# Will this change to a Trainium2 kernel pass its check?

The kernel runs 3 model parts in a row (sana, mpt1b, qwenmoe) on the 8 cores of one Trainium2 chip. It is written with Tile and Bass and kept as a source tree under src/, which a build step joins into one file. The check builds it, runs it in the instruction-level simulator with the race detector on, and compares the outputs with a reference. The source before the change passes.

## The change

~~~diff
--- a/src/common/consts.py
+++ b/src/common/consts.py
@@ -34,7 +34,7 @@
         pairs.append((rows[at + full:at + full + 1, 0:rest], vec[full * P:][None, :]))
         spots.append((name, at, full + 1))
         at += full + 1
-    kit.stream.load(rows, [], pairs)
+    kit.stream.load(rows, pairs, queue=kit.nc.scalar)
     cols = kit.mem.place("block_cols", [P, at], F32)
     for name, first, n in spots:
         kit.live[name] = cols[:, first:first + n]
--- a/src/mpt1b/loads.py
+++ b/src/mpt1b/loads.py
@@ -10,15 +10,15 @@
     live, ins = kit.live, kit.ins
     live["wqkv_m"] = w = kit.mem.place("wqkv_m", [P, 3, cfg.STEPS, cfg.OWN], BF16)
     kit.stream.load(w, [(w[:, j].rearrange("p (c j) n -> p c (j n)", j=2), pairs_of(ins[f"mpt1b_w_{x}"])) for j, x in enumerate("qkv")])
-def projection(kit):
+def projection(kit, after):
     kit.live["wo_m"] = wo = kit.mem.place("wo_m", [P, cfg.STEPS, cfg.OWN], BF16)
-    kit.stream.load(wo, [(wo[:], steps_of(kit.ins["mpt1b_w_o"]))])
-def mlp_up(kit, after):
+    kit.stream.load(wo, [(wo[:], steps_of(kit.ins["mpt1b_w_o"]))], after=after)
+def mlp_up(kit):
     kit.live["wup_m"] = {}
     src = pairs_of(kit.ins["mpt1b_w_up"])
     for c in range(0, 8, 2):
         up = kit.mem.place("wup_m", [P, 4, cfg.HIDDEN], BF16)
-        kit.stream.load(up, [(up[:].rearrange("p (c j) n -> p c (j n)", j=2), src[:, c:c + 2, :])], after=after, short=True)
+        kit.stream.load(up, [(up[:].rearrange("p (c j) n -> p c (j n)", j=2), src[:, c:c + 2, :])], short=True)
         kit.live["wup_m"] |= {2 * c + s: up[:, s, :] for s in range(4)}
 def mlp_down(kit):
     kit.live["wdn_m"] = {}
--- a/src/mpt1b/order.py
+++ b/src/mpt1b/order.py
@@ -35,18 +35,20 @@
         mlp.normalize(kit, 1)
         mlp.statistics(kit, 2)
         mlp.normalize(kit, 2)
-def products(kit, shared, load, send, later):
+def products(kit, shared, send, later, fill):
     live, mem = kit.live, kit.mem
     live |= {"hid_m": {}, "hidT_m": {}}
     live["recv_m"] = {i: mem.place("recv_m", [P, 8, cfg.OWN], BF16) for i in range(cfg.TILES)}
     live["y1"] = kit.nc.dram_tensor("y1_all", [cfg.TILES * P, cfg.WIDTH], BF16)
     with kit.exchange.block("out", [*(x[:] for x in live["recv_m"].values()), live["y1"][:, :], *shared], 11):
-        load(kit, mlp.up(kit, 0, 0))
+        mlp.up(kit, 0, 0)
         mlp.up(kit, 0, 1)
         mlp.turn(kit, 0, 0)
         mlp.up(kit, 1, 0)
         mlp.turn(kit, 0, 1)
+        fill(kit, range(0, 4))
         mlp.down(kit, 0)
+        fill(kit, range(4, 8))
         mlp.up(kit, 1, 1)
         mlp.turn(kit, 1, 0)
         send(kit, 0)
--- a/src/qwenmoe/loads.py
+++ b/src/qwenmoe/loads.py
@@ -3,13 +3,13 @@
 from src.qwenmoe import config as cfg
 def columns(ins):
     return [("g_a_q", ins["qwenmoe_g_a"], cfg.STEPS)]
-def projections(kit, after):
+def projections(kit):
     live, mem, ins = kit.live, kit.mem, kit.ins
     live["wqkv_q"] = w = mem.place("wqkv_q", [P, 3, cfg.STEPS, cfg.OWN], BF16)
     live["brow_q"] = b = mem.place("brow_q", [1, 3 * cfg.OWN], BF16)
     live["turn_q"] = t = mem.place("turn_q", [cfg.SEQS, 2, 64], BF16)
     n = cfg.OWN
-    kit.stream.load(w, [(w[:, j], ins[f"qwenmoe_w_{x}"].rearrange("(p t) n -> p t n", p=P)) for j, x in enumerate("qkv")], after=after)
+    kit.stream.load(w, [(w[:, j], ins[f"qwenmoe_w_{x}"].rearrange("(p t) n -> p t n", p=P)) for j, x in enumerate("qkv")])
     kit.stream.load(b, [], [(b[:, j * n:(j + 1) * n], ins[f"qwenmoe_b_{x}"][None, :]) for j, x in enumerate("qkv")])
     kit.stream.load(t, [], [(t[:, j, :], ins[f"qwenmoe_{x}"][:, :].to_broadcast([cfg.SEQS, 64])) for j, x in enumerate(("cos", "sin"))])
     live["diag_q"] = d = mem.place("diag_q", [P, cfg.PAIRS, cfg.PAIRS], BF16)
--- a/src/qwenmoe/plan.py
+++ b/src/qwenmoe/plan.py
@@ -1,6 +1,6 @@
 SPANS = {
     "wqkv_q": ("outer", 0, 24576, 1), "diag_q": ("outer", 24576, 2048, 1), "brow_q": ("outer", 26624, 1536, 1), "turn_q": ("outer", 28160, 256, 1),
-    "v_q": ("proj", 0, 8192, 2), "kT_q": ("acts", 36864, 16448, 1), "k_q": ("early", 0, 8192, 2), "wo_q": ("up", 0, 8192, 1),
+    "v_q": ("proj", 0, 8192, 2), "kT_q": ("acts", 36864, 16448, 1), "k_q": ("proj", 0, 8192, 2), "wo_q": ("up", 0, 8192, 1),
     "parts_q": ("proj", 28672, 4096, 1), "x_q": ("acts", 8192, 4096, 1), "pick": ("const", 1504, 32, 1),
     "h_q": ("turn", 0, 4096, 1), "y2_q": ("turn", 4096, 4096, 1), "hT_q": ("turn", 8192, 512, 1), "vrow_q": ("turn", 8704, 512, 1),
     "turned_q": ("turn", 9216, 1024, 1), "turn_a": ("turn", 10240, 1024, 1), "turn_b": ("turn", 11264, 1024, 1),
--- a/src/sana/loads.py
+++ b/src/sana/loads.py
@@ -20,6 +20,8 @@
         kit.live[name] = cols[:, k, :]
     kit.stream.load(raw, [], pairs)
     return lambda: kit.nc.vector.tensor_copy(out=cols[:], in_=raw[:])
+def begin(kit):
+    kit.live |= {"x": {}, "wkv": {}, "wq": {}}
 def row_load(kit, i, queue=None):
     kit.live["x"][i] = x = kit.mem.place("x_s", [P, cfg.WIDTH], BF16)
     kit.stream.load(x, [(x[:], kit.ins["sana_x"][i * P:(i + 1) * P, :])], queue=queue)
@@ -33,10 +35,6 @@
     if last:
         out += [(dst[0:64, b - a, :], w[b * P:cfg.WIDTH, cols]), (dst[64:65, b - a, :], bias[None, cols])]
     return out
-def first_rows(kit):
-    kit.live |= {"x": {}, "wkv": {}, "wq": {}}
-    row_load(kit, 0, kit.nc.scalar)
-    row_load(kit, 1, kit.nc.scalar)
 def keys_values(kit):
     live, mem = kit.live, kit.mem
     for c, chunk in enumerate(CHUNKS):
--- a/src/sana/order.py
+++ b/src/sana/order.py
@@ -2,9 +2,11 @@
 from src.common.kit import ACT, BF16, F32, P
 from src.sana import config as cfg, heads, ln_in, loads, mlp
 def first_half(kit, next_load):
-    loads.first_rows(kit)
+    loads.begin(kit)
+    loads.row_load(kit, 0, kit.nc.scalar)
     consts.identity(kit)
     turn_columns = consts.block_columns(kit, loads.first_columns(kit.ins))
+    loads.row_load(kit, 1, kit.nc.scalar)
     loads.keys_values(kit)
     consts.build(kit)
     evac.load_table(kit, ACT.Gelu_apprx_tanh)
@@ -12,21 +14,22 @@
     heads.begin(kit)
     ln_in.stats(kit, 0, range(5))
     ln_in.finish(kit, 0)
-    turn_columns()
     for i in range(cfg.TILES):
         more = i + 1 < cfg.TILES
         if more:
             ln_in.stats(kit, i + 1, range(0, 2))
         ln_in.apply(kit, i)
+        if i == 0:
+            turn_columns()
         ln_in.turn(kit, i)
         if more:
             ln_in.stats(kit, i + 1, range(2, 5))
             ln_in.finish(kit, i + 1)
-        if i == 0:
+        if i == 1:
             loads.queries(kit)
+        if i == 2:
             loads.residuals(kit)
             loads.mix_share(kit)
-        if i == 1:
             own_columns = loads.own_columns(kit, ("g_m", "b_m"))
             loads.row_share(kit, "wup", "sana_w_mup", "sana_b_mup")
             loads.row_share(kit, "wdn", "sana_w_mdown", "sana_b_mdown")
@@ -43,7 +46,7 @@
     live["stat"] = {i: mem.place("stat_all", [P, 8, 6], F32) for i in cfg.ORDER}
     mlp.add_ones(kit, live["h2_all"])
     return [live["mix_all"][:], live["h2_all"][:], *(x[:] for x in live["stat"].values())]
-def mixes(kit, fill):
+def mixes(kit):
     a, b, c, d = cfg.ORDER
     heads.keys_values_out(kit, cfg.TILES - 1)
     with kit.exchange.block("mix", buffers(kit), 12):
@@ -57,12 +60,11 @@
             (heads.mix, b), (heads.turn_queries, c), (heads.queries, d), (heads.send_mix, b),
             (heads.mix, c), (heads.turn_queries, d), (heads.send_mix, c), (heads.mix, d), (heads.send_mix, d),
             (mlp.project, a), (mlp.project, b), (mlp.statistics, a), (mlp.project, c), (mlp.normalize, a), (mlp.statistics, b),
-            (fill[0], range(0, 2)),
-            (mlp.project, d), (mlp.normalize, b), (mlp.up, a), (mlp.statistics, c), (mlp.normalize, c), (fill[0], range(2, 4)),
+            (mlp.project, d), (mlp.normalize, b), (mlp.up, a), (mlp.statistics, c), (mlp.normalize, c),
             (mlp.up, b), (mlp.statistics, d), (mlp.normalize, d),
         ):
             stage(kit, i)
-def products(kit, next_shared, next_rows, fill):
+def products(kit, next_shared, next_rows):
     live, mem = kit.live, kit.mem
     live["hid_all"] = hid = mem.place("hidall_s", [P, cfg.TILES, cfg.STEPS, P], BF16)
     a, b, c, d = cfg.ORDER
@@ -73,7 +75,7 @@
             (mlp.down_start, a), (mlp.up_out, d), (mlp.down, a),
             (mlp.down_start, b), (mlp.down, b), (next_rows[0], a),
             (mlp.down_start, c), (mlp.down, c), (next_rows[1], a), (next_rows[0], b),
-            (mlp.down_start, d), (mlp.down, d), (next_rows[1], b), (next_rows[0], c), (fill[0], range(4, 8)), (next_rows[1], c),
+            (mlp.down_start, d), (mlp.down, d), (next_rows[1], b), (next_rows[0], c), (next_rows[1], c),
         ):
             stage(kit, i)
 
--- a/src/schedule.py
+++ b/src/schedule.py
@@ -9,29 +9,25 @@
     with kit.tc.manual_schedule(engines=ENGINES):
         stages(kit)
 def stages(kit):
-    sana.first_half(kit, early_weights)
+    sana.first_half(kit, mpt_loads.attention)
     columns = consts.columns(kit, mpt_loads.columns(kit.ins) + qwen_loads.columns(kit.ins)), mpt_loads.slopes(kit)
+    sana.mixes(kit)
+    sana.products(kit, mpt_attention.begin(kit), (mpt_attention.statistics, mpt_attention.normalize))
     for finish in columns:
         finish()
-    keys = (qwen_loads.turn_keys,)
-    qwen_loads.cached(kit, "k")
-    sana.mixes(kit, keys)
-    sana.products(kit, mpt_attention.begin(kit), (mpt_attention.statistics, mpt_attention.normalize), keys)
-    mpt_loads.mlp_up(kit, kit.live["turned"])
+    mpt_loads.projection(kit, kit.live["turned"])
+    mpt_loads.mlp_up(kit)
     mpt_loads.mlp_down(kit)
     mpt.attention(kit)
     shared = qwen.begin(kit)
     kit.live["y0"] = y0 = kit.nc.dram_tensor("y0_all", [sana_config.ROWS, sana_config.WIDTH], BF16)
-    mpt.products(kit, [*shared, y0[:, :]], qwen_weights, send_y0, [qwen.ln_in, qwen.qkv, first_output, qwen.attend, qwen.project])
-def early_weights(kit):
-    mpt_loads.attention(kit)
-    mpt_loads.projection(kit)
-def qwen_weights(kit, after):
-    qwen_loads.projections(kit, after)
-    qwen_loads.cached(kit, "v")
+    qwen_loads.cached(kit, "k")
+    qwen_loads.projections(kit)
+    mpt.products(kit, [*shared, y0[:, :]], send_y0, [qwen.ln_in, qwen.qkv, first_output, qwen.attend, qwen.project], qwen_loads.turn_keys)
 def send_y0(kit, i):
     sana_mlp.send_y0(kit, i)
 def first_output(kit):
+    qwen_loads.cached(kit, "v")
     qwen_loads.output(kit)
     for i in range(sana_config.TILES):
         sana_mlp.store(kit, i)
~~~

## Review

The change moves loads between queues and phases and moves k_q from the early region to the proj region. What shapes do the pairs have in the loader that the change moves from Pool to the scalar queue?

~~~text
$ cat -n src/common/consts.py | sed -n '1,44p'
1	from concourse.masks import make_identity
2	from src.common import transpose
3	from src.common.kit import ALU, BF16, F32, P
4	def identity(kit):
5	    kit.live["ident"] = ident = kit.mem.place("ident", [P, P], BF16)
6	    make_identity(kit.nc, ident[:])
7	    kit.live["power"] = power = kit.mem.place("power", [P, 1], F32)
8	    kit.nc.gpsimd.memset(power[:], -0.5)
9	def build(kit):
10	    nc, live = kit.nc, kit.live
11	    live["ones"] = ones = kit.mem.place("ones", [P, P], BF16)
12	    nc.gpsimd.memset(ones[:], 1.0)
13	    live["mask"] = mask = kit.mem.place("mask", [P, P], BF16)
14	    nc.gpsimd.memset(mask[:], 0.0)
15	    for b in range(4):
16	        nc.gpsimd.memset(mask[32 * b:32 * b + 32, 32 * b:32 * b + 32], 1.0)
17	def columns(kit, vectors):
18	    width = sum(n for _, _, n in vectors)
19	    raw, cols = kit.mem.place("cols_raw", [P, width], BF16), kit.mem.place("cols", [P, width], F32)
20	    pairs, at = [], 0
21	    for name, vec, n in vectors:
22	        pairs.append((raw[:, at:at + n], vec.rearrange("(p n) -> p n", n=n)))
23	        kit.live[name] = cols[:, at:at + n]
24	        at += n
25	    kit.stream.load(raw, [], pairs)
26	    return lambda: kit.nc.vector.tensor_copy(out=cols[:], in_=raw[:])
27	def block_columns(kit, vectors):
28	    rows = kit.mem.place("rows", [P, P], BF16)
29	    kit.nc.gpsimd.memset(rows[:], 0.0)
30	    pairs, spots, at = [], [], 0
31	    for name, vec in vectors:
32	        full, rest = vec.shape[0] // P, vec.shape[0] % P
33	        pairs.append((rows[at:at + full, :], vec[0:full * P].rearrange("(r c) -> r c", c=P)))
34	        pairs.append((rows[at + full:at + full + 1, 0:rest], vec[full * P:][None, :]))
35	        spots.append((name, at, full + 1))
36	        at += full + 1
37	    kit.stream.load(rows, [], pairs)
38	    cols = kit.mem.place("block_cols", [P, at], F32)
39	    for name, first, n in spots:
40	        kit.live[name] = cols[:, first:first + n]
41	    def turn():
42	        bank = transpose.blocks(kit, [rows[:]])
43	        kit.nc.vector.tensor_copy(out=cols[:], in_=bank[:, 0, 0:at])
44	    return turn
~~~

In what order does src/schedule.py before the change issue the loads and stages, and on which engines?

~~~text
$ cat -n src/schedule.py | sed -n '1,37p'
1	from concourse import mybir
2	from src.common import consts
3	from src.common.kit import BF16
4	from src.mpt1b import attention as mpt_attention, loads as mpt_loads, order as mpt
5	from src.qwenmoe import attention as qwen, loads as qwen_loads
6	from src.sana import config as sana_config, mlp as sana_mlp, order as sana
7	ENGINES = {getattr(mybir.EngineType, x) for x in ("PE", "Activation", "DVE", "Pool", "SP")}
8	def run(kit):
9	    with kit.tc.manual_schedule(engines=ENGINES):
10	        stages(kit)
11	def stages(kit):
12	    sana.first_half(kit, early_weights)
13	    columns = consts.columns(kit, mpt_loads.columns(kit.ins) + qwen_loads.columns(kit.ins)), mpt_loads.slopes(kit)
14	    for finish in columns:
15	        finish()
16	    keys = (qwen_loads.turn_keys,)
17	    qwen_loads.cached(kit, "k")
18	    sana.mixes(kit, keys)
19	    sana.products(kit, mpt_attention.begin(kit), (mpt_attention.statistics, mpt_attention.normalize), keys)
20	    mpt_loads.mlp_up(kit, kit.live["turned"])
21	    mpt_loads.mlp_down(kit)
22	    mpt.attention(kit)
23	    shared = qwen.begin(kit)
24	    kit.live["y0"] = y0 = kit.nc.dram_tensor("y0_all", [sana_config.ROWS, sana_config.WIDTH], BF16)
25	    mpt.products(kit, [*shared, y0[:, :]], qwen_weights, send_y0, [qwen.ln_in, qwen.qkv, first_output, qwen.attend, qwen.project])
26	def early_weights(kit):
27	    mpt_loads.attention(kit)
28	    mpt_loads.projection(kit)
29	def qwen_weights(kit, after):
30	    qwen_loads.projections(kit, after)
31	    qwen_loads.cached(kit, "v")
32	def send_y0(kit, i):
33	    sana_mlp.send_y0(kit, i)
34	def first_output(kit):
35	    qwen_loads.output(kit)
36	    for i in range(sana_config.TILES):
37	        sana_mlp.store(kit, i)
~~~

Which order do the stages of src/sana/order.py carry before the change?

~~~text
$ cat -n src/sana/order.py | sed -n '1,78p'
1	from src.common import consts, evac
2	from src.common.kit import ACT, BF16, F32, P
3	from src.sana import config as cfg, heads, ln_in, loads, mlp
4	def first_half(kit, next_load):
5	    loads.first_rows(kit)
6	    consts.identity(kit)
7	    turn_columns = consts.block_columns(kit, loads.first_columns(kit.ins))
8	    loads.keys_values(kit)
9	    consts.build(kit)
10	    evac.load_table(kit, ACT.Gelu_apprx_tanh)
11	    ln_in.begin(kit)
12	    heads.begin(kit)
13	    ln_in.stats(kit, 0, range(5))
14	    ln_in.finish(kit, 0)
15	    turn_columns()
16	    for i in range(cfg.TILES):
17	        more = i + 1 < cfg.TILES
18	        if more:
19	            ln_in.stats(kit, i + 1, range(0, 2))
20	        ln_in.apply(kit, i)
21	        ln_in.turn(kit, i)
22	        if more:
23	            ln_in.stats(kit, i + 1, range(2, 5))
24	            ln_in.finish(kit, i + 1)
25	        if i == 0:
26	            loads.queries(kit)
27	            loads.residuals(kit)
28	            loads.mix_share(kit)
29	        if i == 1:
30	            own_columns = loads.own_columns(kit, ("g_m", "b_m"))
31	            loads.row_share(kit, "wup", "sana_w_mup", "sana_b_mup")
32	            loads.row_share(kit, "wdn", "sana_w_mdown", "sana_b_mdown")
33	            next_load(kit)
34	        if i > 0:
35	            heads.keys_values_out(kit, i - 1)
36	        heads.keys_values(kit, i)
37	    own_columns()
38	def buffers(kit):
39	    live, mem = kit.live, kit.mem
40	    live |= {"x1": {}, "hid": {}, "ln2": {}, "y0_own": {}}
41	    live["mix_all"] = mem.place("mixall_s", [P, cfg.TILES, cfg.STEPS, P], BF16)
42	    live["h2_all"] = mem.place("h2all_s", [P, cfg.TILES, cfg.STEPS, P], BF16)
43	    live["stat"] = {i: mem.place("stat_all", [P, 8, 6], F32) for i in cfg.ORDER}
44	    mlp.add_ones(kit, live["h2_all"])
45	    return [live["mix_all"][:], live["h2_all"][:], *(x[:] for x in live["stat"].values())]
46	def mixes(kit, fill):
47	    a, b, c, d = cfg.ORDER
48	    heads.keys_values_out(kit, cfg.TILES - 1)
49	    with kit.exchange.block("mix", buffers(kit), 12):
50	        heads.queries(kit, a)
51	        heads.states(kit)
52	        heads.turn_queries(kit, a)
53	        heads.queries(kit, b)
54	        mlp.residual(kit)
55	        for stage, i in (
56	            (heads.mix, a), (heads.turn_queries, b), (heads.queries, c), (heads.send_mix, a),
57	            (heads.mix, b), (heads.turn_queries, c), (heads.queries, d), (heads.send_mix, b),
58	            (heads.mix, c), (heads.turn_queries, d), (heads.send_mix, c), (heads.mix, d), (heads.send_mix, d),
59	            (mlp.project, a), (mlp.project, b), (mlp.statistics, a), (mlp.project, c), (mlp.normalize, a), (mlp.statistics, b),
60	            (fill[0], range(0, 2)),
61	            (mlp.project, d), (mlp.normalize, b), (mlp.up, a), (mlp.statistics, c), (mlp.normalize, c), (fill[0], range(2, 4)),
62	            (mlp.up, b), (mlp.statistics, d), (mlp.normalize, d),
63	        ):
64	            stage(kit, i)
65	def products(kit, next_shared, next_rows, fill):
66	    live, mem = kit.live, kit.mem
67	    live["hid_all"] = hid = mem.place("hidall_s", [P, cfg.TILES, cfg.STEPS, P], BF16)
68	    a, b, c, d = cfg.ORDER
69	    with kit.exchange.block("hid", [hid[:], *next_shared], 10):
70	        mlp.add_ones(kit, hid)
71	        for stage, i in (
72	            (mlp.up_out, a), (mlp.up, c), (mlp.up_out, b), (mlp.up, d), (mlp.up_out, c),
73	            (mlp.down_start, a), (mlp.up_out, d), (mlp.down, a),
74	            (mlp.down_start, b), (mlp.down, b), (next_rows[0], a),
75	            (mlp.down_start, c), (mlp.down, c), (next_rows[1], a), (next_rows[0], b),
76	            (mlp.down_start, d), (mlp.down, d), (next_rows[1], b), (next_rows[0], c), (fill[0], range(4, 8)), (next_rows[1], c),
77	        ):
78	            stage(kit, i)
~~~

Which offsets in the regions outer, proj, up, early and turn do the tiles of the qwenmoe plan take, beside the k_q line that the change moves?

~~~text
$ cat -n src/qwenmoe/plan.py | sed -n '1,9p'
1	SPANS = {
2	    "wqkv_q": ("outer", 0, 24576, 1), "diag_q": ("outer", 24576, 2048, 1), "brow_q": ("outer", 26624, 1536, 1), "turn_q": ("outer", 28160, 256, 1),
3	    "v_q": ("proj", 0, 8192, 2), "kT_q": ("acts", 36864, 16448, 1), "k_q": ("early", 0, 8192, 2), "wo_q": ("up", 0, 8192, 1),
4	    "parts_q": ("proj", 28672, 4096, 1), "x_q": ("acts", 8192, 4096, 1), "pick": ("const", 1504, 32, 1),
5	    "h_q": ("turn", 0, 4096, 1), "y2_q": ("turn", 4096, 4096, 1), "hT_q": ("turn", 8192, 512, 1), "vrow_q": ("turn", 8704, 512, 1),
6	    "turned_q": ("turn", 9216, 1024, 1), "turn_a": ("turn", 10240, 1024, 1), "turn_b": ("turn", 11264, 1024, 1),
7	    "vT_q": ("turn", 12288, 128, 1), "pT_q": ("turn", 12416, 128, 1), "own_q": ("turn", 12544, 64, 1), "new_q": ("turn", 12608, 128, 1),
8	    "mixT_q": ("const", 1600, 64, 1), "qe_q": ("turn", 8192, 514, 1), "qp_q": ("turn", 8736, 514, 1), "part_q": ("turn", 0, 4096, 1),
9	}
~~~

Which tiles of mpt1b lie in proj, up, early, outer and acts, where the moved loads write?

~~~text
$ cat -n src/mpt1b/plan.py | sed -n '1,10p'
1	SPANS = {
2	    "wqkv_m": ("proj", 0, 24576, 1), "wo_m": ("proj", 24576, 8192, 1), "wdn_m": ("early", 0, 8192, 4), "wup_m": ("up", 0, 8192, 4),
3	    "slope": ("const", 1440, 8, 1), "slope_raw": ("const", 1472, 4, 1),
4	    "kT_m": ("outer", 10112, 1536, 1), "v_m": ("outer", 11648, 1536, 1), "qk_m": ("outer", 13184, 1024, 2),
5	    "qT_m": ("outer", 15232, 512, 2), "mixed_m": ("outer", 16256, 512, 2),
6	    "s_m": ("outer", 20224, 1536, 2), "soft_e": ("outer", 23296, 768, 2), "soft_p": ("outer", 24832, 768, 2), "pT_m": ("outer", 26368, 768, 2),
7	    "gap": ("outer", 27904, 1536, 1),
8	    "hT_m": ("early", 18432, 12288, 1), "mixall_m": ("acts", 0, 12288, 1), "h2all_m": ("acts", 12288, 12288, 1), "alibi": ("acts", 55296, 3072, 1),
9	    "hid_m": ("acts", 24576, 2048, 2), "hidT_m": ("acts", 28672, 2048, 3), "part_m": ("acts", 0, 4096, 2), "recv_m": ("proj", 16384, 4096, 3),
10	}
~~~

The change removes the after argument of the qwenmoe projection load and calls it earlier than before. What do turn_keys and cached in src/qwenmoe/loads.py read, write and place?

~~~text
$ cat -n src/qwenmoe/loads.py | sed -n '1,35p'
1	from src.common import evac, transpose
2	from src.common.kit import BF16, P
3	from src.qwenmoe import config as cfg
4	def columns(ins):
5	    return [("g_a_q", ins["qwenmoe_g_a"], cfg.STEPS)]
6	def projections(kit, after):
7	    live, mem, ins = kit.live, kit.mem, kit.ins
8	    live["wqkv_q"] = w = mem.place("wqkv_q", [P, 3, cfg.STEPS, cfg.OWN], BF16)
9	    live["brow_q"] = b = mem.place("brow_q", [1, 3 * cfg.OWN], BF16)
10	    live["turn_q"] = t = mem.place("turn_q", [cfg.SEQS, 2, 64], BF16)
11	    n = cfg.OWN
12	    kit.stream.load(w, [(w[:, j], ins[f"qwenmoe_w_{x}"].rearrange("(p t) n -> p t n", p=P)) for j, x in enumerate("qkv")], after=after)
13	    kit.stream.load(b, [], [(b[:, j * n:(j + 1) * n], ins[f"qwenmoe_b_{x}"][None, :]) for j, x in enumerate("qkv")])
14	    kit.stream.load(t, [], [(t[:, j, :], ins[f"qwenmoe_{x}"][:, :].to_broadcast([cfg.SEQS, 64])) for j, x in enumerate(("cos", "sin"))])
15	    live["diag_q"] = d = mem.place("diag_q", [P, cfg.PAIRS, cfg.PAIRS], BF16)
16	    kit.nc.gpsimd.memset(d[:], 0.0)
17	def cached(kit, name):
18	    live, src = kit.live, kit.ins[f"qwenmoe_{name}_past"]
19	    live[f"{name}_q"] = {}
20	    for h in range(cfg.HEADS):
21	        tile = kit.mem.place(f"{name}_q", [P, cfg.SEQS, 2, P], BF16)
22	        kit.stream.load(tile, [(tile[:].rearrange("p b t e -> p b (t e)"), src[:, h].rearrange("b (p t) e -> p b (t e)", t=2))])
23	        live[f"{name}_q"] |= {h * cfg.SEQS + b: tile[:, b] for b in range(cfg.SEQS)}
24	def turn_keys(kit, groups):
25	    if groups[0] == 0:
26	        kit.live["kT_q"] = kit.mem.place("kT_q", [P, cfg.PAIRS, cfg.PAST + 1], BF16)
27	    keys, kT = kit.live["k_q"], kit.live["kT_q"]
28	    for g in groups:
29	        bank = transpose.blocks(kit, [keys[j][:, t, :] for j in range(4 * g, 4 * g + 4) for t in (0, 1)], "keys")
30	        evac.copy(kit, kT[:, 4 * g:4 * g + 4, 0:cfg.PAST].rearrange("p j (t s) -> p j t s", t=2),
31	                  bank[:].rearrange("p (j t) s -> p j t s", t=2), "act" if g % 2 else "dve")
32	def output(kit):
33	    live, mem = kit.live, kit.mem
34	    live["wo_q"] = wo = mem.place("wo_q", [P, cfg.HEADS, cfg.WIDTH], BF16)
35	    kit.stream.load(wo, [(wo[:], kit.ins["qwenmoe_w_o"].rearrange("(h p) n -> p h n", p=P))])
~~~

The change moves the fill stages into products of src/mpt1b/order.py. What stands before and after those places in the order?

~~~text
$ cat -n src/mpt1b/order.py | sed -n '1,73p'
1	from src.common import evac
2	from src.common.kit import ACT, BF16, F32, P
3	from src.mpt1b import attention as att, config as cfg, mlp
4	HALF = range(0, 8), range(8, 16)
5	def attention(kit):
6	    live, mem = kit.live, kit.mem
7	    live["mix_m"] = mix = mem.place("mixall_m", [P, cfg.TILES, cfg.STEPS, P], BF16)
8	    live["h2_m"] = h2 = mem.place("h2all_m", [P, cfg.TILES, cfg.STEPS, P], BF16)
9	    live["stat_m"] = {i: mem.place("stat_all", [P, 8, 6], F32) for i in range(cfg.TILES)}
10	    live |= {"x1_m": {}, "ln2_m": {}}
11	    with kit.exchange.block("mpt", [mix[:], h2[:], *(x[:] for x in live["stat_m"].values())], 9):
12	        evac.load_table(kit, ACT.Exp)
13	        att.biases(kit)
14	        att.qkv(kit, 0)
15	        att.turn_qk(kit, 0)
16	        att.qkv(kit, 1, HALF[0])
17	        att.scores(kit, 0)
18	        att.qkv(kit, 1, HALF[1])
19	        att.turn_qk(kit, 1)
20	        att.values(kit, 0)
21	        att.qkv(kit, 2, HALF[0])
22	        att.scores(kit, 1)
23	        att.qkv(kit, 2, HALF[1])
24	        att.turn_qk(kit, 2)
25	        att.values(kit, 1)
26	        att.scores(kit, 2)
27	        mlp.project(kit, 0)
28	        att.values(kit, 2)
29	        mlp.project(kit, 1)
30	        evac.load_table(kit, ACT.Gelu_apprx_tanh)
31	        mlp.statistics(kit, 0)
32	        mlp.project(kit, 2)
33	        mlp.normalize(kit, 0)
34	        mlp.statistics(kit, 1)
35	        mlp.normalize(kit, 1)
36	        mlp.statistics(kit, 2)
37	        mlp.normalize(kit, 2)
38	def products(kit, shared, load, send, later):
39	    live, mem = kit.live, kit.mem
40	    live |= {"hid_m": {}, "hidT_m": {}}
41	    live["recv_m"] = {i: mem.place("recv_m", [P, 8, cfg.OWN], BF16) for i in range(cfg.TILES)}
42	    live["y1"] = kit.nc.dram_tensor("y1_all", [cfg.TILES * P, cfg.WIDTH], BF16)
43	    with kit.exchange.block("out", [*(x[:] for x in live["recv_m"].values()), live["y1"][:, :], *shared], 11):
44	        load(kit, mlp.up(kit, 0, 0))
45	        mlp.up(kit, 0, 1)
46	        mlp.turn(kit, 0, 0)
47	        mlp.up(kit, 1, 0)
48	        mlp.turn(kit, 0, 1)
49	        mlp.down(kit, 0)
50	        mlp.up(kit, 1, 1)
51	        mlp.turn(kit, 1, 0)
52	        send(kit, 0)
53	        mlp.finish(kit, 0)
54	        send(kit, 1)
55	        mlp.up(kit, 2, 0)
56	        mlp.turn(kit, 1, 1)
57	        later[0](kit)
58	        mlp.down(kit, 1)
59	        later[1](kit)
60	        mlp.up(kit, 2, 1)
61	        mlp.turn(kit, 2, 0)
62	        send(kit, 2)
63	        mlp.finish(kit, 1)
64	        send(kit, 3)
65	        later[2](kit)
66	        mlp.turn(kit, 2, 1)
67	        mlp.down(kit, 2)
68	        later[3](kit)
69	        mlp.store(kit, 0)
70	        mlp.store(kit, 1)
71	        mlp.finish(kit, 2)
72	        mlp.store(kit, 2)
73	        later[4](kit)
~~~

The lines of the two plans, with the change, put k_q and v_q in proj below recv_m. The columns are now finished after sana.products, which runs the mpt1b normalize stages. Does normalize in src/mpt1b/attention.py read g_a_m?

~~~text
$ cat -n src/mpt1b/attention.py | sed -n '1,70p'
1	from src.common import evac, matmul, norm, rows, softmax, transpose
2	from src.common.kit import ALU, BF16, F32, P
3	from src.mpt1b import config as cfg
4	N = cfg.OWN
5	def biases(kit):
6	    nc, mem, live = kit.nc, kit.mem, kit.live
7	    n = cfg.TILES * P
8	    gap = mem.place("gap", [P, n], F32)
9	    nc.gpsimd.iota(gap[:], pattern=[[-1, n]], base=n - P, channel_multiplier=1, allow_small_or_imprecise_dtypes=True)
10	    live["alibi"] = alibi = mem.place("alibi", [P, cfg.HEADS, n], F32)
11	    for h in range(cfg.HEADS):
12	        nc.vector.tensor_scalar(alibi[:, h, :], gap[:], live["slope"][:, h:h + 1], None, op0=ALU.mult)
13	        nc.gpsimd.affine_select(out=alibi[:, h, :], in_=alibi[:, h, :], pattern=[[-1, n]], compare_op=ALU.is_ge,
14	                                fill=cfg.MASKED, base=n - P, channel_multiplier=1)
15	def begin(kit):
16	    live, mem = kit.live, kit.mem
17	    live["hT_m"] = hT = mem.place("hT_m", [P, cfg.TILES, cfg.STEPS, P], BF16)
18	    live["stat_y0"] = {i + cfg.FIRST: mem.place("stat_all", [P, 8, 6], F32) for i in range(cfg.TILES)}
19	    live["kT_m"] = mem.place("kT_m", [P, cfg.HEADS, cfg.TILES * P], BF16)
20	    live["v_m"] = mem.place("v_m", [P, cfg.TILES, N], BF16)
21	    live |= {"qk_m": {}, "qT_m": {}, "p_m": {}, "ab_m": {}, "ln1_m": {}}
22	    return [hT[:], *(x[:] for x in live["stat_y0"].values())]
23	def statistics(kit, row_tile):
24	    kit.live["ln1_m"][row_tile] = norm.finish(kit, kit.live["stat_y0"][row_tile][:], cfg.EPS)
25	def normalize(kit, row_tile):
26	    live = kit.live
27	    h = rows.normalized(kit, live["y0_own"][row_tile][:, 0:N], live["ln1_m"][row_tile])
28	    rows.turn_and_send(kit, h[:], live["hT_m"][:, row_tile - cfg.FIRST], "tr2", live["g_a_m"], pairs=True)
29	def qkv(kit, i, part=range(cfg.STEPS)):
30	    live, mem, nc = kit.live, kit.mem, kit.nc
31	    hT, w = live["hT_m"], live["wqkv_m"]
32	    if part[0] == 0:
33	        live["ab_m"][i] = mem.bank("ab", [P, 2 * N]), mem.bank("c", [P, N])
34	    ab, c = live["ab_m"][i]
35	    for s in part:
36	        edge = dict(start=s == 0, stop=s == cfg.STEPS - 1)
37	        nc.tensor.matmul(ab[:], lhsT=hT[:, i, s, :], rhs=w[:, 0:2, s, :], **edge)
38	        nc.tensor.matmul(c[:], lhsT=hT[:, i, s, :], rhs=w[:, 2, s, :], **edge)
39	    if part[-1] == cfg.STEPS - 1:
40	        live["qk_m"][i] = qk = mem.place("qk_m", [P, 2 * N], BF16)
41	        evac.copy(kit, qk[:], ab[:], "dve")
42	        evac.copy(kit, live["v_m"][:, i, :], c[:], "act")
43	def turn_qk(kit, i):
44	    live = kit.live
45	    bank = transpose.blocks(kit, [live["qk_m"][i][:, b * P:(b + 1) * P] for b in range(4)], "tr2")
46	    live["qT_m"][i] = qT = kit.mem.place("qT_m", [P, cfg.HEADS, P], BF16)
47	    evac.copy(kit, qT[:], bank[:, 0:2, :], "act")
48	    evac.copy(kit, live["kT_m"][:, :, i * P:(i + 1) * P], bank[:, 2:4, :], "dve")
49	def scores(kit, i):
50	    live, mem, nc = kit.live, kit.mem, kit.nc
51	    n, full = (i + 1) * P, cfg.TILES * P
52	    for h in range(cfg.HEADS):
53	        bank = mem.bank("s", [P, n])
54	        nc.tensor.matmul(bank[:], lhsT=live["qT_m"][i][:, h, :], rhs=live["kT_m"][:, h, 0:n], start=True, stop=True)
55	        s = mem.place("s_m", [P, full], F32)
56	        nc.vector.scalar_tensor_tensor(s[:, :n], bank[:], cfg.SCALE, live["alibi"][:, h, full - n:], op0=ALU.mult, op1=ALU.add)
57	        live["p_m"][i, h] = softmax.rows(kit, s[:, :n], P)
58	def values(kit, i):
59	    live, mem = kit.live, kit.mem
60	    mixed = mem.place("mixed_m", [P, cfg.HEADS, P], BF16)
61	    out = mem.bank("pv", [P, cfg.HEADS, P])
62	    for h in range(cfg.HEADS):
63	        p = live["p_m"][i, h]
64	        turned = transpose.blocks(kit, [p[:, b * P:(b + 1) * P] for b in range(i + 1)], "tr2")
65	        pT = mem.place("pT_m", [P, cfg.TILES, P], BF16)
66	        evac.copy(kit, pT[:, :i + 1, :], turned[:], "act" if h else "dve")
67	        matmul.add_up(kit.nc, out[:, h, :], [(live["v_m"][:, b, h * P:(h + 1) * P], pT[:, b, :]) for b in range(i + 1)])
68	    evac.copy(kit, mixed[:], out[:], "act")
69	    every = live["mix_m"][:, i].rearrange("p (c h) r -> p c h r", h=cfg.HEADS)
70	    kit.exchange.send((every, mixed[:], "R p h r -> S p R h r", None))
~~~

Open is who reads the column tiles whose writers the change delays: block_columns now turned after ln_in.apply of tile 0, and cols finished after sana.products. Which lines of src/ read g_a, b_a, g_a_m, g_m_m, g_a_q or the slope?

~~~text
$ grep -rnE '"(g_a|b_a|g_a_m|g_m_m|g_a_q|g_m|b_m|slope|turned|wo_m)"\]|def turn_and_send|gain' src
src/mpt1b/mlp.py:7:    matmul.add_up(kit.nc, bank[:], [(live["mix_m"][:, i, s, :], live["wo_m"][:, s, :]) for s in range(cfg.STEPS)])
src/mpt1b/mlp.py:16:    rows.turn_and_send(kit, h[:], live["h2_m"][:, i], "tr2", live["g_m_m"], pairs=True)
src/mpt1b/attention.py:12:        nc.vector.tensor_scalar(alibi[:, h, :], gap[:], live["slope"][:, h:h + 1], None, op0=ALU.mult)
src/mpt1b/attention.py:28:    rows.turn_and_send(kit, h[:], live["hT_m"][:, row_tile - cfg.FIRST], "tr2", live["g_a_m"], pairs=True)
src/mpt1b/loads.py:14:    kit.live["wo_m"] = wo = kit.mem.place("wo_m", [P, cfg.STEPS, cfg.OWN], BF16)
src/mpt1b/loads.py:33:    kit.live["slope"] = slope = kit.mem.place("slope", [P, cfg.HEADS], F32)
src/qwenmoe/attention.py:14:        gain = live["g_a_q"][:, first:first + 8].unsqueeze(2).to_broadcast([P, 8, cfg.SEQS])
src/qwenmoe/attention.py:15:        nc.vector.tensor_tensor(hT[:, first:first + 8, :], bank[:, :, 1:cfg.ROWS:2], gain, op=ALU.mult)
src/sana/mlp.py:33:    rows.turn_and_send(kit, h[:], live["h2_all"][:, i], scale=live["g_m"], bias=live["b_m"])
src/sana/ln_in.py:23:            evac.affine(kit, live["hT"][:n, s, i * P:(i + 1) * P], bank[:n, b, :], live["g_a"][:n, s:s + 1], live["b_a"][:n, s:s + 1], "act")
src/schedule.py:20:    mpt_loads.mlp_up(kit, kit.live["turned"])
src/common/rows.py:10:def turn_and_send(kit, rows, every, kind="tr", scale=None, bias=None, pairs=False):
src/common/rows.py:23:            kit.live["turned"] = evac.affine(kit, mine[:n, b, :], bank[:n, b, :], scale[:n, b:b + 1], bias and bias[:n, b:b + 1], engine)
~~~

normalize passes g_a_m to turn_and_send inside sana.products, while the changed schedule writes cols after it. Does turn_and_send read its scale on an engine?

~~~text
$ cat -n src/common/rows.py | sed -n '1,27p'
1	from src.common import evac, norm, transpose
2	from src.common.kit import BF16, F32, P
3	def send_stats(kit, x, every):
4	    mine = norm.stats(kit, x, 1, kit.mem.place("stat_own", [P, 1, 6], F32))
5	    kit.exchange.send((every, mine[:, 0, :], "R p f -> S p R f", None))
6	def normalized(kit, x, ln):
7	    h = kit.mem.place("normal", [P, x.shape[-1]], BF16)
8	    norm.apply(kit, h[:], x, *ln)
9	    return h
10	def turn_and_send(kit, rows, every, kind="tr", scale=None, bias=None, pairs=False):
11	    rest = rows.shape[-1] - 2 * P
12	    parts = [slice(0, 2 * P, 2), slice(1, 2 * P, 2)] if pairs else [slice(0, P), slice(P, 2 * P)]
13	    parts += [slice(2 * P, 2 * P + rest)] if rest else []
14	    bank = transpose.blocks(kit, [rows[:, at] for at in parts], kind)
15	    mine = kit.mem.place("turned", [P, 3, P], BF16)
16	    if scale is None:
17	        evac.copy(kit, mine[:, 0:2, :], bank[:, 0:2, :], "dve")
18	        if rest:
19	            evac.copy(kit, mine[:rest, 2, :], bank[:rest, 2, :], "act")
20	    else:
21	        for b, engine in zip(range(len(parts)), ("act", "dve", "act")):
22	            n = rest if b == 2 else P
23	            kit.live["turned"] = evac.affine(kit, mine[:n, b, :], bank[:n, b, :], scale[:n, b:b + 1], bias and bias[:n, b:b + 1], engine)
24	    moves = [(every[:, 0:16, :].rearrange("p (c j) r -> p c j r", j=2), mine[:, 0:2, :], "R p j f -> S p R j f", None)]
25	    if rest:
26	        moves.append((every[0:4 * rest, 16:18, :], mine[:rest, 2, :], "R (p h) f -> S (R p) h f", {"h": 2}))
27	    kit.exchange.send(*moves)
~~~

The grep over src/ listed g_a and b_a read in src/sana/ln_in.py line 23, whose columns the change turns after ln_in.apply of tile 0. Does that line belong to apply or to turn?

~~~text
$ cat -n src/sana/ln_in.py | sed -n '1,23p'
1	from src.common import evac, norm, transpose
2	from src.common.kit import BF16, P
3	from src.sana import config as cfg
4	def begin(kit):
5	    kit.live["hT"] = hT = kit.mem.place("hT_s", [P, cfg.STEPS, cfg.ROWS], BF16)
6	    kit.nc.gpsimd.memset(hT[64:65, 17, :], 1.0)
7	    kit.live |= {"ln1_stat": {}, "ln1": {}}
8	def stats(kit, i, part):
9	    live = kit.live
10	    live["ln1_stat"][i] = norm.stats(kit, live["x"][i][:], cfg.STAT_CHUNKS, live["ln1_stat"].get(i), part)
11	def finish(kit, i):
12	    kit.live["ln1"][i] = norm.finish(kit, kit.live["ln1_stat"][i], cfg.EPS)
13	def apply(kit, i):
14	    x = kit.live["x"][i][:]
15	    norm.apply(kit, x, x, *kit.live["ln1"][i])
16	def turn(kit, i):
17	    live, h = kit.live, kit.live["x"][i]
18	    for first in range(0, cfg.STEPS, 6):
19	        steps = range(first, first + 6)
20	        bank = transpose.blocks(kit, [h[:, s * P:min((s + 1) * P, cfg.WIDTH)] for s in steps])
21	        for b, s in enumerate(steps):
22	            n = min(P, cfg.WIDTH - s * P)
23	            evac.affine(kit, live["hT"][:n, s, i * P:(i + 1) * P], bank[:n, b, :], live["g_a"][:n, s:s + 1], live["b_a"][:n, s:s + 1], "act")
~~~

src/common/rows.py line 23 reads the scale slices in evac.affine. Does evac.affine hand the scale slice to an engine instruction as a per-partition operand?

~~~text
$ grep -rnE 'def affine|scale|activation|tensor_scalar' src/common/evac.py
9:        kit.nc.scalar.activation(out, src, ACT.Relu)
11:        kit.nc.vector.tensor_scalar(out, src, 0.0, None, op0=ALU.max)
12:def affine(kit, out, src, scale, bias, engine):
14:        return kit.nc.scalar.activation(out, src, ACT.Identity, scale=scale, bias=0.0 if bias is None else bias)
16:        return kit.nc.vector.tensor_scalar(out, src, scale, None, op0=ALU.mult)
17:    return kit.nc.vector.tensor_scalar(out, src, scale, bias, op0=ALU.mult, op1=ALU.add)
19:    kit.nc.scalar.activation(kit.mem.place("spare", [1, 1], mybir.dt.float32)[:], kit.live["ident"][0:1, 0:1], func)
~~~

The column write moved behind its reader: normalize in sana.products reads g_a_m before the two finishers run. Unproved stays whether the build refuses such a read. Does the changed kernel fail on that read?

## Verdict

1. The change moves loads between queues and phases, moves k_q to proj, and moves the finishers from before sana.mixes to after sana.products.
2. k_q and v_q share proj 0 to 16384. kT_q takes the transposes in both fill stages, and v is loaded later in first_output. recv_m starts at 16384, so it is clear of k_q.
3. wo_m lies in proj 24576, is read in mlp.project, and is loaded before mpt.attention.
4. block_columns: g_a and b_a are read in ln_in.turn (line 23), still after turn_columns.
5. Heaviest risk: consts.columns line 26 is the write of cols, run by finish. sana.products calls normalize for tiles a, b and c. Line 28 of src/mpt1b/attention.py passes g_a_m, a slice of cols, to rows.py line 23, where evac.affine reads it. Before the change finish ran first. Now the read precedes the write, so Tile has no write to wait for. The slice is unwritten, likely reported by the simulator as a bad read.

Forecast: bad read.

## The check

~~~text
tile_stack_sana_mpt1b_qwenmoe.py: 30 modules, 1079 lines
E   concourse.bass_interp.WorkerFailure: Worker process crashed during simulation: 1 (exit code 1), 2 (exit code 1), 3 (exit code 1), 4 (exit code 1), 5 (exit code 1), 6 (exit code 1), 7 (exit code 1), 8 (exit code 1)
E   Worker 1 raised RuntimeError: Attempt to read data for sbuf tensor cols_651 (id: 52) accessed memory that's uninitialized [len(self.mem_ids) = 287]
E   caused by RuntimeError: in instruction I-1304: OpDebugInfo(OpDebugInfoData { op_name: None, tensorizer_id: None, filename: Some("tile_stack_sana_mpt1b_qwenmoe.py"), lineno: Some(206), bass_funcname: Some("common_evac__affine"), kernel_name: Some("test_tile_stack_sana_mpt1b_qwenmoe:timed_kernel"), 
E   (The other workers' errors are in this exception's `raised`, and on stderr.)
1 failed
~~~

## Finding the cause

The run did fail on it: every worker crashed, and worker 1 names cols_651 as uninitialized in common_evac__affine. What order do the finishers, sana.mixes and sana.products have in the changed src/schedule.py?

~~~text
$ cat -n src/schedule.py | sed -n '1,33p'
1	from concourse import mybir
2	from src.common import consts
3	from src.common.kit import BF16
4	from src.mpt1b import attention as mpt_attention, loads as mpt_loads, order as mpt
5	from src.qwenmoe import attention as qwen, loads as qwen_loads
6	from src.sana import config as sana_config, mlp as sana_mlp, order as sana
7	ENGINES = {getattr(mybir.EngineType, x) for x in ("PE", "Activation", "DVE", "Pool", "SP")}
8	def run(kit):
9	    with kit.tc.manual_schedule(engines=ENGINES):
10	        stages(kit)
11	def stages(kit):
12	    sana.first_half(kit, mpt_loads.attention)
13	    columns = consts.columns(kit, mpt_loads.columns(kit.ins) + qwen_loads.columns(kit.ins)), mpt_loads.slopes(kit)
14	    sana.mixes(kit)
15	    sana.products(kit, mpt_attention.begin(kit), (mpt_attention.statistics, mpt_attention.normalize))
16	    for finish in columns:
17	        finish()
18	    mpt_loads.projection(kit, kit.live["turned"])
19	    mpt_loads.mlp_up(kit)
20	    mpt_loads.mlp_down(kit)
21	    mpt.attention(kit)
22	    shared = qwen.begin(kit)
23	    kit.live["y0"] = y0 = kit.nc.dram_tensor("y0_all", [sana_config.ROWS, sana_config.WIDTH], BF16)
24	    qwen_loads.cached(kit, "k")
25	    qwen_loads.projections(kit)
26	    mpt.products(kit, [*shared, y0[:, :]], send_y0, [qwen.ln_in, qwen.qkv, first_output, qwen.attend, qwen.project], qwen_loads.turn_keys)
27	def send_y0(kit, i):
28	    sana_mlp.send_y0(kit, i)
29	def first_output(kit):
30	    qwen_loads.cached(kit, "v")
31	    qwen_loads.output(kit)
32	    for i in range(sana_config.TILES):
33	        sana_mlp.store(kit, i)
~~~

Which lines of src/ place cols, cols_raw and slope_raw?

~~~text
$ grep -rnE '"(cols|cols_raw|slope_raw|slope)"|consts\.columns|mpt_attention\.(begin|normalize)' src
src/mpt1b/plan.py:3:    "slope": ("const", 1440, 8, 1), "slope_raw": ("const", 1472, 4, 1),
src/mpt1b/attention.py:12:        nc.vector.tensor_scalar(alibi[:, h, :], gap[:], live["slope"][:, h:h + 1], None, op0=ALU.mult)
src/mpt1b/loads.py:31:    raw = kit.mem.place("slope_raw", [P, cfg.HEADS], BF16)
src/mpt1b/loads.py:33:    kit.live["slope"] = slope = kit.mem.place("slope", [P, cfg.HEADS], F32)
src/schedule.py:13:    columns = consts.columns(kit, mpt_loads.columns(kit.ins) + qwen_loads.columns(kit.ins)), mpt_loads.slopes(kit)
src/schedule.py:15:    sana.products(kit, mpt_attention.begin(kit), (mpt_attention.statistics, mpt_attention.normalize))
src/common/arena.py:17:    "block_cols": ("const", 1024, 160, 1), "cols": ("const", 1184, 160, 1), "cols_raw": ("small", 1600, 96, 1), "spare": ("const", 1408, 4, 1), "power": ("const", 1376, 4, 1),
src/common/consts.py:19:    raw, cols = kit.mem.place("cols_raw", [P, width], BF16), kit.mem.place("cols", [P, width], F32)
~~~

Lines 14 to 17 of src/schedule.py run sana.mixes and sana.products before the finishers, and the grep shows cols placed in src/common/consts.py line 19. Does the kernel pass when the finishers stand between sana.mixes and sana.products?

Worker 1 raised on a read of uninitialized memory of cols in common_evac__affine. src/common/consts.py line 26 fills cols with a Vector copy when the returned finisher is called. src/mpt1b/attention.py line 28 passes live["g_a_m"], a slice of cols, to turn_and_send, and src/common/rows.py line 23 reads it in evac.affine. normalize runs as next_rows[1] within sana.products. The change to src/schedule.py moved the loop over columns from before sana.mixes to after sana.products (lines 16 and 17), so the read is traced before the first write. Tile can order the read behind no earlier write of cols, and the bytes are still empty when the instruction runs.

~~~diff
--- a/src/schedule.py
+++ b/src/schedule.py
@@ -12,9 +12,9 @@
     sana.first_half(kit, mpt_loads.attention)
     columns = consts.columns(kit, mpt_loads.columns(kit.ins) + qwen_loads.columns(kit.ins)), mpt_loads.slopes(kit)
     sana.mixes(kit)
-    sana.products(kit, mpt_attention.begin(kit), (mpt_attention.statistics, mpt_attention.normalize))
     for finish in columns:
         finish()
+    sana.products(kit, mpt_attention.begin(kit), (mpt_attention.statistics, mpt_attention.normalize))
     mpt_loads.projection(kit, kit.live["turned"])
     mpt_loads.mlp_up(kit)
     mpt_loads.mlp_down(kit)
~~~

The two Vector finishers are traced after sana.mixes and before the normalize stages, so the affine reads of g_a_m should wait for the copy into cols and the uninitialized read should disappear. The kernel likely passes, since the other moved loads keep Tile's own order; a further fault in the moved key transposes is possible but less likely.

~~~text
tile_stack_sana_mpt1b_qwenmoe.py: 30 modules, 1079 lines
Relative error of output 0 in the simulator: 2.831e-03
Relative error of output 1 in the simulator: 4.243e-03
Relative error of output 2 in the simulator: 5.217e-03
1 passed
~~~

The fix was run again with one part left out at a time (lines of the changed kernel):
- src/schedule.py:15: needed; without it: E   AssertionError
- src/schedule.py:18: needed; without it: E   KeyError: 'hT_m'

## Why

The change moved the loop over columns in src/schedule.py from before sana.mixes to after sana.products. That loop calls the finisher returned by consts.columns, whose vector copy at src/common/consts.py line 26 fills cols. Within sana.products, normalize in src/mpt1b/attention.py passes g_a_m, a slice of cols, to turn_and_send, and src/common/rows.py line 23 reads it through evac.affine. The read was thus written ahead of the copy, and worker 1 stopped in common_evac__affine on uninitialized memory of cols_651. With the loop moved between sana.mixes and sana.products and the rest of the change kept, the check passed.

In these runs the kernel failed with the copy into cols written after the normalize stages that read g_a_m, and held with it written before sana.products, either ahead of sana.mixes or behind it.

Read before the verdict: src/common/consts.py:1-44, src/schedule.py:1-37, src/sana/order.py:1-78, src/qwenmoe/plan.py:1-9, src/mpt1b/plan.py:1-10, src/qwenmoe/loads.py:1-35, src/mpt1b/order.py:1-73, src/mpt1b/attention.py:1-70, src/common/rows.py:1-27, src/sana/ln_in.py:1-23.
